# Will this change to a Trainium2 kernel pass its check?

The kernel runs 3 model parts in a row (qwen306, citri, f5) on the 8 cores of one Trainium2 chip. It is written with Tile and Bass and kept as a source tree under src/, which a build step joins into one file. The check builds it, runs it in the instruction-level simulator with the race detector on, and compares the outputs with a reference. The source before the change passes.

## The change

~~~diff
--- a/src/citri/taps.py
+++ b/src/citri/taps.py
@@ -27,14 +27,14 @@
         nc.vector.tensor_copy(w[n + "_bf"], w[n])
     w["squeezed"] = const(f"squeezed{b}", [SQ + 1, 1], BF16)
     nc.vector.memset(w["squeezed"], 1.0)
-def matrices(ctx, b):
-    g, w, n = ctx.nc.gpsimd, ctx.kept[f"citri{b}"], 6
-    w["diag"] = ctx.sb(f"taps_diag{b}", [P, TAPS * KD, P], BF16, plan.DIAG + 7680 * b)
+PIECES = 5
+def matrix(ctx, b, i):
+    w, n = ctx.kept[f"citri{b}"], TAPS * KD // PIECES
+    if i == 0:
+        w["diag"] = ctx.sb(f"taps_diag{b}", [P, TAPS * KD, P], BF16, plan.DIAG + 7680 * b)
     ident = ctx.kept["ident"].unsqueeze(1).to_broadcast([P, n, P])
-    def build(i):
-        taps = w["taps"][:, i : i + n].unsqueeze(2).to_broadcast([P, n, P])
-        return lambda: g.tensor_tensor(w["diag"][:, i : i + n, :], ident, taps, ALU.mult)
-    return [build(i) for i in range(0, TAPS * KD, n)]
+    taps = w["taps"][:, n * i : n * i + n].unsqueeze(2).to_broadcast([P, n, P])
+    ctx.nc.gpsimd.tensor_tensor(w["diag"][:, n * i : n * i + n, :], ident, taps, ALU.mult)
 def biases(ctx, b):
     nc, const, w = ctx.nc, ctx.arena.const, ctx.kept[f"citri{b}"]
     up = [ctx.stream.take(f"cup{b}_{j}") for j in range(3)]
--- a/src/qwen/attention.py
+++ b/src/qwen/attention.py
@@ -63,6 +63,6 @@
             exchange.scatter(self.ctx, self.recv[h], send)
     def steps(self, fill):
         stages = [(2, self.normalize), (0, self.scores), (0, self.shift), (1, self.exponents), (2, self.turn)]
-        stages += [(2, self.evacuate), (3, self.mix), (3, self.store)]
+        stages += [(3, self.evacuate), (5, self.store), (4, self.mix)]
         return pipeline.Pipeline(HEADS * TT, stages, fill)
 
--- a/src/qwen/config.py
+++ b/src/qwen/config.py
@@ -6,5 +6,4 @@
 FRONT, CITRI, HALO = 48, 80, 4
 SPLIT = 384
 OWN = FRONT + CITRI + 2 * HALO
-XCOLS = T + HALO
 
--- a/src/qwen/load.py
+++ b/src/qwen/load.py
@@ -1,4 +1,4 @@
-from src.common.base import ALU, BF16, P
+from src.common.base import ALU, BF16, F32, P
 from src.common.vectors import Columns
 from src.qwen import plan
 from src.qwen.config import HD, KD, TT
@@ -11,11 +11,13 @@
     kept["x"] = []
     for i in range(2):
         tile_of_x(ctx, i, nc.scalar)
-    w = ctx.sb("wqkv", [P, KD, 512], BF16, plan.WQKV)
-    for name, lo, hi in (("q", 0, 256), ("k", 256, 384), ("v", 384, 512)):
-        src = ins[f"qwen306_w_{name}"][:, :].rearrange("(k p) n -> p k n", p=P)
-        nc.sync.dma_start(out=w[:, :, lo:hi], in_=src)
-    kept["vec"] = Columns(ctx, "qwen", ["qwen306_g_a", "qwen306_g_m"], plan.PROB, nc.gpsimd)
+    w = ctx.sb("wqkv", [P, KD * 512], BF16, plan.WQKV)
+    for name, lo, cols in (("q", 0, 256), ("k", 256, 128), ("v", 384, 128)):
+        src = ins[f"qwen306_w_{name}"][:, :].rearrange("(p k) n -> p (k n)", p=P)
+        nc.sync.dma_start(out=w[:, KD * lo : KD * (lo + cols)], in_=src)
+    g_a = ctx.sb("g_a_in", [P, KD], BF16, plan.PROB)
+    nc.gpsimd.dma_start(out=g_a, in_=ins["qwen306_g_a"][:].rearrange("(p k) -> p k", p=P))
+    kept["vec"] = Columns(ctx, "qwen", ["qwen306_g_m"], plan.PROB + 32, nc.gpsimd)
     raw = ctx.sb("trig_raw", [P, 2, TT, HD // 2], BF16, plan.RAW)
     gains = ctx.sb("trig_gain", [P, 2, HD], BF16, plan.RAW + 2048)
     for i, name in enumerate(("qn", "kn")):
@@ -26,11 +28,15 @@
         tile_of_x(ctx, i, nc.sync)
     cos = ctx.sb("cos", [P, TT, 3, HD], BF16, plan.TABLES)
     sin = ctx.sb("sin", [P, TT, 3, HD], BF16, plan.TABLES + 6144)
-    kept.update(wqkv=w, trig_raw=raw, trig_gain=gains, cos=cos, sin=sin)
+    kept.update(wqkv=w, g_a_in=g_a, trig_raw=raw, trig_gain=gains, cos=cos, sin=sin)
 def gain_rows(ctx):
-    w, g = ctx.kept["wqkv"], ctx.kept["vec"]["qwen306_g_a"]
-    for k in range(KD):
-        ctx.nc.vector.tensor_scalar(w[:, k, :], w[:, k, :], g[:, k : k + 1], None, ALU.mult)
+    nc, w, const = ctx.nc, ctx.kept["wqkv"], ctx.arena.const
+    g = const("g_a", [P, KD], F32)
+    nc.vector.tensor_copy(g, ctx.kept["g_a_in"])
+    parts = [w[:, KD * lo : KD * hi].rearrange("p (k n) -> p k n", k=KD) for lo, hi in ((0, 256), (256, 384), (384, 512))]
+    for part in parts:
+        nc.vector.tensor_tensor(part, part, g.unsqueeze(2).to_broadcast(list(part.shape)), ALU.mult)
+    ctx.kept["w_qkv"] = parts
 def tables(ctx, tiles):
     raw, gains, cos, sin = (ctx.kept[n] for n in ("trig_raw", "trig_gain", "cos", "sin"))
     half, n_tiles = HD // 2, tiles.stop - tiles.start
--- a/src/qwen/plan.py
+++ b/src/qwen/plan.py
@@ -4,6 +4,7 @@
 TABLES = WQKV + 8192
 RAW = TABLES + 2 * 6144
 XT = WORK
+OWN_ROWS = XT
 QKT = XT + 16512
 VALS = QKT + 6144
 MIXS = VALS + 2048
--- a/src/qwen/qkv.py
+++ b/src/qwen/qkv.py
@@ -1,13 +1,12 @@
 from src.common import norms, pipeline, turn
 from src.common.base import ACT, ALU, AX, BF16, F32, P, ds
 from src.qwen import plan
-from src.qwen.config import CITRI, EPS, FRONT, HALO, HD, KD, OWN, SCALE, SPLIT, T, TT, XCOLS
+from src.qwen.config import CITRI, EPS, FRONT, HALO, HD, KD, OWN, SCALE, SPLIT, T, TT
 LO, HI = slice(0, HD // 2), slice(HD // 2, HD)
 class Qkv:
     def __init__(self, ctx):
-        self.ctx, nc = ctx, ctx.nc
-        self.xT = ctx.sb("xT", [P, KD, XCOLS + 4], BF16, plan.XT)
-        nc.gpsimd.memset(self.xT[:, :, T:], 0.0)
+        self.ctx = ctx
+        self.xT = ctx.sb("xT", [P, KD, T], BF16, plan.XT)
         self.qkT = ctx.sb("qkT", [P, 3, T], BF16, plan.QKT)
         self.vals = ctx.sb("vals", [P, TT, HD], BF16, plan.VALS)
         self.small = ctx.sb("qk_small", [P, TT, 12], F32, plan.SMALL)
@@ -15,7 +14,7 @@
     def turn_x(self, i):
         t = self.banks["x", i] = self.ctx.bank(f"xturn{i}", [P, KD, P], BF16, i % 2)
         x = self.ctx.kept["x"][i]
-        turn.blocks(self.ctx, t, [x[:, P * k : P * k + P] for k in range(KD)])
+        turn.blocks(self.ctx, t, [x[:, k::KD] for k in range(KD)])
     def evacuate_x(self, i):
         turn.split(self.ctx, self.xT[:, :, P * i : P * i + P], self.banks.pop(("x", i)), 4)
     def square_x(self, i):
@@ -28,9 +27,9 @@
         norms.rsqrt_by_pow(self.ctx, s[:, 3:4], s[:, 1:2])
     def matmuls(self, i):
         ps = self.banks["qkv", i] = self.ctx.bank(f"qkv{i}", [P, 4 * HD], F32, 2 + i % 2)
-        w = self.ctx.kept["wqkv"]
-        for k in range(KD):
-            self.ctx.nc.tensor.matmul(ps, self.xT[:, k, P * i : P * i + P], w[:, k, :], start=k == 0, stop=k == KD - 1)
+        for cols, w in zip((slice(0, 256), slice(256, 384), slice(384, 512)), self.ctx.kept["w_qkv"]):
+            for k in range(KD):
+                self.ctx.nc.tensor.matmul(ps[:, cols], self.xT[:, k, P * i : P * i + P], w[:, k, :], start=k == 0, stop=k == KD - 1)
     def copy_out(self, i):
         nc, ps = self.ctx.nc, self.banks.pop(("qkv", i))
         at = plan.TEMP + (i % plan.TEMP_BUFS) * plan.TEMP_BUF
@@ -70,14 +69,25 @@
         stages = [(4, self.scale), (0, self.turn_x), (1, self.matmuls), (4, self.turn_qk), (2, self.copy_out)]
         stages += [(0, self.evacuate_x), (0, self.square_x), (1, self.x_factor), (2, self.sums)]
         stages += [(2, self.qk_factors), (2, self.rope), (5, self.evacuate_qk)]
-        self.ctx.kept.update(qkT=self.qkT, vals=self.vals, xT=self.xT)
+        self.ctx.kept.update(qkT=self.qkT, vals=self.vals)
         pipeline.run(TT, stages, fill)
+def load_own(ctx):
+    nc, x, me, rows = ctx.nc, ctx.ins["qwen306_x"], ctx.kept["pid_sync"], []
+    for i, (first, n) in enumerate(((me * FRONT, FRONT), (me * CITRI + SPLIT - HALO, CITRI + HALO), (me % 7 * CITRI + SPLIT + CITRI, HALO))):
+        at = plan.OWN_ROWS + 2048 * min(i, 1)
+        if i < 2:
+            tile = ctx.sb(f"x_own{i}", [FRONT, KD * P] if i == 0 else [CITRI + 2 * HALO, KD * P], BF16, at)
+            rows.append(tile)
+        part = tile[:n] if i < 2 else tile[CITRI + HALO :]
+        nc.sync.dma_start(out=part, in_=x[ds(first, n), :])
+    ctx.kept["x_own"] = rows
 def keep_own(ctx):
-    g, xT, me = ctx.nc.gpsimd, ctx.kept["xT"], ctx.kept["pid"]
-    own = ctx.sb("xres", [P, KD, OWN], BF16, plan.XRES)
-    g.tensor_copy(own[:, :, :FRONT], xT[:, :, ds(me * FRONT, FRONT)])
-    g.tensor_copy(own[:, :, FRONT:], xT[:, :, ds(me * CITRI + (SPLIT - HALO), CITRI + 2 * HALO)])
-    left = own[:, :, FRONT : FRONT + HALO]
-    g.tensor_scalar(left, left, ctx.kept["not_first"], None, ALU.mult)
+    nc, own = ctx.nc, ctx.sb("xres", [P, KD, OWN], BF16, plan.XRES)
+    for b, (cols, rows) in enumerate(zip((slice(0, FRONT), slice(FRONT, OWN)), ctx.kept["x_own"])):
+        t = ctx.bank(f"own_turned{b}", [P, KD, rows.shape[0]], BF16, 4 + b)
+        turn.blocks(ctx, t, [rows[:, P * k : P * k + P] for k in range(KD)])
+        nc.scalar.copy(own[:, :, cols], t)
+    for cols, flag in ((slice(FRONT, FRONT + HALO), "not_first"), (slice(OWN - HALO, OWN), "not_last")):
+        nc.vector.tensor_scalar(own[:, :, cols], own[:, :, cols], ctx.kept[flag], None, ALU.mult)
     ctx.kept["xres"] = own
 
--- a/src/schedule.py
+++ b/src/schedule.py
@@ -24,35 +24,38 @@
     arena.close()
 def start(ctx):
     kept = ctx.kept
+    kept["pid_sync"] = ctx.nc.sync.partition_id()
     kept["to_first"] = exchange.ToFirst(ctx)
     consts.first(ctx)
     load.start(ctx)
     consts.build(ctx)
     act.use(ctx, act.EXP)
-    ctx.stream.add(oproj.loads(ctx) + mod.loads(ctx) + mlp.loads(ctx))
+    hidden = mlp.loads(ctx)
+    ctx.stream.add(oproj.loads(ctx) + hidden[:2] + mod.loads(ctx) + hidden[2:])
     ctx.stream.add(citri_ffn.loads(ctx, 0) + citri_ffn.loads(ctx, 1) + prepare.loads(ctx))
     ctx.stream.add(f5_oproj.loads(ctx) + f5_ffn.loads(ctx))
     for b in range(2):
         taps.load(ctx, b)
     mod.load(ctx)
     ctx.stream.start(8)
+    load.gain_rows(ctx)
     kept["vec"].turn(7)
-    load.gain_rows(ctx)
     load.tables(ctx, slice(0, 4))
     consts.flags(ctx)
 def qwen(ctx):
     heads, att = qkv.Qkv(ctx), attention.Attention(ctx)
-    vectors = [lambda: taps.vectors(ctx, 0), lambda: taps.vectors(ctx, 1), lambda: mod.vectors(ctx), lambda: mod.condition(ctx)]
-    steps = att.steps(spread(vectors, 9, 2))
+    steps = att.steps({})
     heads.run(merge({0: [lambda: load.tables(ctx, slice(4, 8))]}, spread([steps.step] * 4, 9)))
-    qkv.keep_own(ctx)
+    qkv.load_own(ctx)
     ctx.stream.start(RING_SLOTS)
     steps.run()
+    qkv.keep_own(ctx)
     prepare.load(ctx)
     oproj.run(ctx, att.recv)
-    build = taps.matrices(ctx, 0) + taps.matrices(ctx, 1)
-    late = {1: [lambda: mod.run(ctx)], 20: [lambda: prepare.widen(ctx)], 22: [lambda: mod.columns(ctx)]}
-    mlp.Mlp(ctx).run(merge(spread(build, 3), late), {1: [lambda: prepare.tables(ctx)]})
+    vectors = [lambda: taps.vectors(ctx, 0), lambda: taps.vectors(ctx, 1), lambda: mod.vectors(ctx), lambda: mod.condition(ctx)]
+    build = [lambda i=i, b=b: taps.matrix(ctx, b, i) for b in range(2) for i in range(taps.PIECES)]
+    late = {5: [lambda: mod.run(ctx)], 20: [lambda: prepare.widen(ctx)], 22: [lambda: mod.columns(ctx)]}
+    mlp.Mlp(ctx).run(merge(spread(vectors, 1), late, spread(build, 7)), {1: [lambda: prepare.tables(ctx)]})
 def citri(ctx):
     def first_wait():
         for work in taps.biases(ctx, 1):
~~~

## Review

The change moves the qwen input path, the owned rows, the attention pipeline order and the start order. Where does src/schedule.py place each step of the qwen phase, and what precedes and follows the moved calls?

~~~text
$ cat -n src/schedule.py | sed -n '1,79p'
1	from src.citri import blocks, taps
2	from src.citri import ffn as citri_ffn
3	from src.citri import output as y1_output
4	from src.common import act, consts, exchange, warm
5	from src.common.arena import RING_SLOTS, Arena
6	from src.common.base import P, BF16, Ctx
7	from src.common.pipeline import merge, spread
8	from src.common.stream import Stream
9	from src.f5 import attention as f5_attention
10	from src.f5 import enter, mod, prepare
11	from src.f5 import ffn as f5_ffn
12	from src.f5 import oproj as f5_oproj
13	from src.f5 import plan as fplan
14	from src.qwen import attention, load, mlp, oproj, output, qkv
15	def run(tc, ins, outs):
16	    arena = Arena(tc)
17	    ctx = Ctx(tc, ins, outs, arena)
18	    ctx.stream = Stream(ctx)
19	    with tc.manual_schedule():
20	        start(ctx)
21	        qwen(ctx)
22	        citri(ctx)
23	        f5(ctx)
24	    arena.close()
25	def start(ctx):
26	    kept = ctx.kept
27	    kept["to_first"] = exchange.ToFirst(ctx)
28	    consts.first(ctx)
29	    load.start(ctx)
30	    consts.build(ctx)
31	    act.use(ctx, act.EXP)
32	    ctx.stream.add(oproj.loads(ctx) + mod.loads(ctx) + mlp.loads(ctx))
33	    ctx.stream.add(citri_ffn.loads(ctx, 0) + citri_ffn.loads(ctx, 1) + prepare.loads(ctx))
34	    ctx.stream.add(f5_oproj.loads(ctx) + f5_ffn.loads(ctx))
35	    for b in range(2):
36	        taps.load(ctx, b)
37	    mod.load(ctx)
38	    ctx.stream.start(8)
39	    kept["vec"].turn(7)
40	    load.gain_rows(ctx)
41	    load.tables(ctx, slice(0, 4))
42	    consts.flags(ctx)
43	def qwen(ctx):
44	    heads, att = qkv.Qkv(ctx), attention.Attention(ctx)
45	    vectors = [lambda: taps.vectors(ctx, 0), lambda: taps.vectors(ctx, 1), lambda: mod.vectors(ctx), lambda: mod.condition(ctx)]
46	    steps = att.steps(spread(vectors, 9, 2))
47	    heads.run(merge({0: [lambda: load.tables(ctx, slice(4, 8))]}, spread([steps.step] * 4, 9)))
48	    qkv.keep_own(ctx)
49	    ctx.stream.start(RING_SLOTS)
50	    steps.run()
51	    prepare.load(ctx)
52	    oproj.run(ctx, att.recv)
53	    build = taps.matrices(ctx, 0) + taps.matrices(ctx, 1)
54	    late = {1: [lambda: mod.run(ctx)], 20: [lambda: prepare.widen(ctx)], 22: [lambda: mod.columns(ctx)]}
55	    mlp.Mlp(ctx).run(merge(spread(build, 3), late), {1: [lambda: prepare.tables(ctx)]})
56	def citri(ctx):
57	    def first_wait():
58	        for work in taps.biases(ctx, 1):
59	            work()
60	    def second_wait():
61	        output.run(ctx)
62	        prepare.weights(ctx)
63	        prepare.up_bias(ctx)
64	    blocks.first(ctx, ctx.kept["y0T"][:, :6, 48:], first_wait)
65	    blocks.second(ctx, second_wait)
66	def f5(ctx):
67	    kept = ctx.kept
68	    enter.run(ctx)
69	    y1_output.run(ctx)
70	    warm.matmuls(ctx, 12, 7)
71	    heads = f5_attention.Attention(ctx)
72	    enter.residual(ctx)
73	    send = heads.run()
74	    base = f5_oproj.gate_base(ctx, "f5_x1", kept["mod"][2], kept["f5_xr"], kept["f5"]["b_o"])
75	    recv = ctx.sb("f5_mix_recv", [P, 8, 64], BF16, fplan.MIXR)
76	    exchange.scatter(ctx, recv, send.rearrange("p (s t) -> p s t", s=8))
77	    warm.matmuls(ctx, 8, 7)
78	    kept["to_first"].store()
79	    f5_ffn.output(ctx, f5_ffn.Ffn(ctx, *f5_oproj.run(ctx, recv, base)).run())
~~~

XT starts at WORK, and the new OWN_ROWS equals XT, so the owned rows land on the xT tile after heads.run. How does src/common/arena.py place tiles and banks, and how does it order tiles at the same offset?

~~~text
$ cat -n src/common/arena.py | sed -n '1,37p'
1	from contextlib import ExitStack
2	from concourse import mybir
3	BANK = 2048
4	RING_SLOT, RING_SLOTS = 8192, 13
5	RING = 0
6	LATE = RING + 8 * RING_SLOT
7	CONST = RING + RING_SLOT * RING_SLOTS
8	CONST_BYTES = 10240
9	WORK = CONST + CONST_BYTES
10	LIMIT = 192 * 1024
11	def nbytes(shape, dtype):
12	    size = mybir.dt.size(dtype)
13	    for n in shape[1:]:
14	        size *= n
15	    return size
16	class Arena:
17	    def __init__(self, tc):
18	        self.tc, self.stack = tc, ExitStack()
19	        self.sbuf = self.stack.enter_context(tc.sbuf_pool(name="arena", bufs=1))
20	        self.psum = self.stack.enter_context(tc.psum_pool(name="banks", bufs=1))
21	        self.const_at = CONST
22	        self.count = 0
23	    def close(self):
24	        self.stack.close()
25	    def tag(self):
26	        self.count += 1
27	        return f"t{self.count}"
28	    def sb(self, name, shape, dtype, at):
29	        assert at % 32 == 0 and at + nbytes(shape, dtype) <= LIMIT, (name, at)
30	        return self.sbuf.tile(list(shape), dtype, name=name, tag=self.tag(), offset=at)
31	    def const(self, name, shape, dtype):
32	        at = self.const_at
33	        self.const_at += -(-nbytes(shape, dtype) // 32) * 32
34	        assert self.const_at <= CONST + CONST_BYTES, name
35	        return self.sb(name, shape, dtype, at)
36	    def bank(self, name, shape, dtype, bank):
37	        return self.psum.tile(list(shape), dtype, name=name, tag=self.tag(), offset=bank * BANK)
~~~

The arena gives each tile its own tag and an explicit offset; ordering of tiles at one offset is not in those lines. Which pages in docs explain releases, overlapping offsets and manual scheduling?

~~~text
$ grep -rnE 'offset=|overlap|manual_schedule|manual schedule|release' docs
(library or docs, not printed)
~~~

It pointed to docs/trainium-docs/programming-models/02-tile.md, lines 29 to 61, where hand-placed tiles may overlap and first writes get waits. What exactly do those lines and the following ones promise about displaced tiles and the point of displacement?

~~~text
$ cat -n docs/trainium-docs/programming-models/02-tile.md | sed -n '36,112p'
(library or docs, not printed)
~~~

The page says the first write of a hand-placed tile waits for the last use of tiles written earlier on its bytes. Hazards: OWN_ROWS on xT, the attention stage lags, stream order against takes, late vectors. Which buffers and banks do the reordered stages of src/qwen/attention.py rotate?

~~~text
$ cat -n src/qwen/attention.py | sed -n '1,67p'
1	from src.common import exchange, pipeline, softmax, turn
2	from src.common.base import BF16, F32, P
3	from src.qwen import plan
4	from src.qwen.config import CITRI, FRONT, HALO, HEADS, OWN, SPLIT, TT
5	FIRST, END = FRONT + HALO, FRONT + HALO + CITRI
6	GROUPS = [(0, SPLIT)] + [(SPLIT + 2 * CITRI * g, SPLIT + 2 * CITRI * (g + 1)) for g in range(4)]
7	class Attention:
8	    def __init__(self, ctx):
9	        self.ctx, self.kept = ctx, ctx.kept
10	        self.small = ctx.sb("att_small", [P, HEADS * TT, 4], F32, plan.SMALL + 512)
11	        self.s, self.prob, self.turned, self.pt, self.banks, self.recv = {}, {}, {}, {}, {}, []
12	        self.send = [ctx.sb(f"mix_send{h}", [P, 8, OWN], BF16, plan.MIXS + 2176 * h) for h in range(HEADS)]
13	        for send in self.send:
14	            ctx.nc.gpsimd.memset(send[:, 0, FRONT:FIRST], 0.0)
15	            ctx.nc.gpsimd.memset(send[:, 7, END:], 0.0)
16	    def scores(self, n):
17	        nc, qkT = self.ctx.nc, self.kept["qkT"]
18	        h, i = divmod(n, TT)
19	        wide = P * (i + 1)
20	        s = self.s[n] = self.ctx.bank(f"s{n}", [P, wide], F32, 2 * (n % 2))
21	        for lo in range(0, wide, 512):
22	            hi = min(wide, lo + 512)
23	            nc.tensor.matmul(s[:, lo:hi], qkT[:, h, P * i : P * i + P], qkT[:, 2, lo:hi], start=True, stop=hi < wide)
24	        nc.tensor.matmul(s[:, wide - P :], self.kept["ident"], self.kept["causal"], start=False, stop=True)
25	    def shift(self, n):
26	        softmax.shift(self.ctx, self.s[n], self.small[:, n])
27	    def exponents(self, n):
28	        s = self.s.pop(n)
29	        self.prob[n] = self.ctx.sb(f"p{n}", list(s.shape), BF16, plan.PROB + (n % plan.PROB_BUFS) * 2048)
30	        softmax.exponents(self.ctx, self.prob[n], s, self.small[:, n])
31	    def normalize(self, n):
32	        softmax.normalize(self.ctx, self.prob[n], self.small[:, n])
33	    def turn(self, n):
34	        prob, blocks = self.prob.pop(n), n % TT + 1
35	        self.turned[n] = self.ctx.bank(f"pturn{n}", [P, blocks, P], BF16, 4 + n % 2)
36	        turn.blocks(self.ctx, self.turned[n], [prob[:, P * j : P * j + P] for j in range(blocks)])
37	    def evacuate(self, n):
38	        blocks = n % TT + 1
39	        self.pt[n] = self.ctx.sb(f"pt{n}", [P, blocks, P], BF16, plan.PT + (n % plan.PT_BUFS) * 2048)
40	        turn.evacuate(self.ctx, True, self.pt[n], self.turned.pop(n))
41	    def mix(self, n):
42	        (h, i), pt = divmod(n, TT), self.pt.pop(n)
43	        for g, (lo, hi) in enumerate(GROUPS):
44	            first, last = max(lo, P * i), min(hi, P * i + P)
45	            if first >= last:
46	                continue
47	            if lo >= P * i:
48	                self.banks[g] = self.ctx.bank(f"mix{h}_{g}", [P, hi - lo], F32, 6 + g % 2)
49	            for j in range(i + 1):
50	                out, rhs = self.banks[g][:, first - lo : last - lo], pt[:, j, first - P * i : last - P * i]
51	                self.ctx.nc.tensor.matmul(out, self.kept["vals"][:, j, :], rhs, start=j == 0, stop=j == i)
52	    def store(self, n):
53	        (h, i), copy = divmod(n, TT), self.ctx.nc.vector.tensor_copy
54	        send = self.send[h]
55	        for g, (lo, hi) in enumerate(GROUPS):
56	            if P * i < hi <= P * i + P:
57	                part = send[:, :, :FRONT] if g == 0 else send[:, 2 * g - 2 : 2 * g, FIRST:END]
58	                copy(part, self.banks.pop(g).rearrange("p (s a) -> p s a", a=part.shape[2]))
59	        if i == TT - 1:
60	            copy(send[:, 1:, FRONT:FIRST], send[:, :7, END - HALO : END])
61	            copy(send[:, :7, END:], send[:, 1:, FIRST : FIRST + HALO])
62	            self.recv.append(self.ctx.sb(f"mix_recv{h}", [P, 8, OWN], BF16, plan.MIXR + 2176 * h))
63	            exchange.scatter(self.ctx, self.recv[h], send)
64	    def steps(self, fill):
65	        stages = [(2, self.normalize), (0, self.scores), (0, self.shift), (1, self.exponents), (2, self.turn)]
66	        stages += [(2, self.evacuate), (3, self.mix), (3, self.store)]
67	        return pipeline.Pipeline(HEADS * TT, stages, fill)
~~~

How do the lag and the list position of a stage decide program order, and how do spread and merge assign the fill work to steps?

~~~text
$ cat -n src/common/pipeline.py | sed -n '1,25p'
1	class Pipeline:
2	    def __init__(self, count, stages, fill=None):
3	        self.count, self.stages, self.fill, self.next = count, stages, fill or {}, 0
4	        self.steps = count + max(lag for lag, _ in stages)
5	    def step(self):
6	        if self.next < self.steps:
7	            for lag, stage in self.stages:
8	                if 0 <= self.next - lag < self.count:
9	                    stage(self.next - lag)
10	            for other in self.fill.get(self.next, ()):
11	                other()
12	            self.next += 1
13	    def run(self):
14	        while self.next < self.steps:
15	            self.step()
16	def run(count, stages, fill=None):
17	    Pipeline(count, stages, fill).run()
18	def spread(work, first, step=1, each=1):
19	    return {first + step * (i // each): work[i : i + each] for i in range(0, len(work), each)}
20	def merge(*fills):
21	    out = {}
22	    for fill in fills:
23	        for step, work in fill.items():
24	            out.setdefault(step, []).extend(work)
25	    return out
~~~

The new order puts store of n before mix of n+1 exactly as before, turned is read one step after turn with banks 4 and 5, and pt is read within 3 buffers, so that hazard closes on attention.py 29 to 67. In load.py the old layout is (k p); the change uses (p k) on both w and g_a and x[:, k::KD] on x, so feature p*KD+k meets in all three. For the late vectors, what does turn of Columns in src/common/vectors.py wait on?

~~~text
$ cat -n src/common/vectors.py | sed -n '1,24p'
1	from src.common.base import BF16, F32, P
2	class Columns:
3	    def __init__(self, ctx, name, names, rows_at, queue=None):
4	        n, self.ctx, self.name, self.where, self.cols = 0, ctx, name, {}, None
5	        parts = []
6	        for v in names:
7	            ap = ctx.ins[v]
8	            flat = ap[:] if len(ap.shape) == 1 else ap[:, :].flatten()
9	            count = flat.shape[0] // P
10	            parts.append((flat.rearrange("(k p) -> k p", p=P), n, count))
11	            self.where[v] = slice(n, n + count)
12	            n += count
13	        assert n <= P
14	        self.rows = ctx.sb(name + "_rows", [n, P], BF16, rows_at)
15	        for src, first, count in parts:
16	            (queue or ctx.nc.sync).dma_start(out=self.rows[first : first + count, :], in_=src)
17	    def turn(self, bank):
18	        n = self.rows.shape[0]
19	        turned = self.ctx.bank(self.name + "_turned", [P, n], BF16, bank)
20	        self.ctx.nc.tensor.transpose(turned, self.rows, self.ctx.kept["ident"][:n, :n])
21	        self.cols = self.ctx.arena.const(self.name + "_cols", [P, n], F32)
22	        self.ctx.nc.vector.tensor_copy(self.cols, turned)
23	    def __getitem__(self, v):
24	        return self.cols[:, self.where[v]]
~~~

The stream order changed, with two hidden loads moved ahead of the mod loads. How does src/common/stream.py tie slots, queue and takes together?

~~~text
$ cat -n src/common/stream.py | sed -n '1,32p'
1	from src.common.arena import RING, RING_SLOT, RING_SLOTS
2	from src.common.base import BF16
3	class Stream:
4	    def __init__(self, ctx):
5	        self.ctx, self.loads, self.next, self.tiles, self.open, self.slots = ctx, [], 0, {}, [], RING_SLOTS
6	    def add(self, loads):
7	        self.loads += loads
8	    def start(self, slots=None):
9	        self.slots = slots or self.slots
10	        while self.next < len(self.loads) and len(self.open) < self.slots:
11	            key, shape, parts = self.loads[self.next]
12	            at = RING + RING_SLOT * (self.next % RING_SLOTS)
13	            tile = self.ctx.sb(f"w_{key}", shape, BF16, at)
14	            for src, cols in parts:
15	                self.ctx.nc.sync.dma_start(out=tile if cols is None else tile[:, :, cols], in_=src)
16	            self.tiles[key] = tile
17	            self.open.append(key)
18	            self.next += 1
19	    def take(self, key):
20	        return self.tiles[key]
21	    def done(self, key):
22	        assert self.open[0] == key, (self.open[0], key)
23	        self.open.pop(0)
24	        self.start()
25	def row_blocks(key, weight, rows):
26	    src = weight[:, :].rearrange("(k p) n -> p k n", p=128)
27	    count, cols = src.shape[1] // rows, src.shape[2]
28	    return [(f"{key}{j}", [128, rows, cols], [(src[:, rows * j : rows * j + rows, :], None)]) for j in range(count)]
29	def column_blocks(key, weight, width):
30	    src = weight[:, :].rearrange("(k p) n -> p k n", p=128)
31	    rows, count = src.shape[1], src.shape[2] // width
32	    return [(f"{key}{j}", [128, rows, width], [(src[:, :, width * j : width * j + width], None)]) for j in range(count)]
~~~

stream.py line 22 asserts that done meets the head of the open list, so the done order in the mlp and mod work must equal the new load order. In which step does src/qwen/mlp.py take and finish each hidden load, and which banks and bytes does it use?

~~~text
$ cat -n src/qwen/mlp.py | sed -n '1,54p'
1	from src.common import pipeline
2	from src.common.base import ACT, ALU, BF16, F32, P
3	from src.common.stream import column_blocks, row_blocks
4	from src.qwen import oproj, plan
5	from src.qwen.config import FT, KD, OWN
6	GROUPS = ((6, 7, 0), (1, 2, 3), (4, 5))
7	def loads(ctx):
8	    gate, up = (column_blocks(f"q{n}", ctx.ins[f"qwen306_w_{n}"], 512) for n in ("gate", "up"))
9	    return [x for pair in zip(gate, up) for x in pair] + row_blocks("qdown", ctx.ins["qwen306_w_down"], 4)
10	class Mlp:
11	    def __init__(self, ctx):
12	        self.ctx, self.banks, self.both, self.act = ctx, {}, {}, {}
13	        self.hid = ctx.sb("hid", [P, FT, OWN], BF16, plan.HID)
14	    def matmuls(self, m):
15	        nc, xg, stream, j = self.ctx.nc, self.ctx.kept["xg"], self.ctx.stream, m // 4
16	        ps = self.banks[m] = self.ctx.bank(f"gate_up{m}", [P, 2, OWN], F32, 4 + m % 4)
17	        cols = slice(P * (m % 4), P * (m % 4) + P)
18	        for i, w in enumerate((stream.take(f"qgate{j}"), stream.take(f"qup{j}"))):
19	            for k in range(KD):
20	                nc.tensor.matmul(ps[:, i, :], w[:, k, cols], xg[:, k, :], start=k == 0, stop=k == KD - 1)
21	        if m == 0:
22	            oproj.factor(self.ctx)
23	        if m % 4 == 3:
24	            stream.done(f"qgate{j}")
25	            stream.done(f"qup{j}")
26	    def scale(self, m):
27	        rstd, at = self.ctx.kept["rstd_m"], plan.GATE + plan.GATE_BUF * (m % 4)
28	        both = self.both[m] = self.ctx.sb(f"gate_up_n{m}", [P, 2, OWN], F32, at)
29	        self.ctx.nc.vector.tensor_tensor(both, self.banks.pop(m), rstd.unsqueeze(1).to_broadcast([P, 2, OWN]), ALU.mult)
30	    def activate(self, m):
31	        act = self.act[m] = self.ctx.sb(f"act{m}", [P, OWN], F32, plan.GATE + plan.GATE_BUF * (m % 4) + 1088)
32	        self.ctx.nc.scalar.activation(act, self.both[m][:, 0, :], ACT.Silu)
33	    def multiply(self, m):
34	        self.ctx.nc.vector.tensor_tensor(self.hid[:, m, :], self.act.pop(m), self.both.pop(m)[:, 1, :], ALU.mult)
35	    def down(self, b):
36	        nc, down = self.ctx.nc, [self.ctx.stream.take(f"qdown{j}") for j in range(FT // 4)]
37	        ps = self.banks[b] = self.ctx.bank(f"down{b}", [P, len(GROUPS[b]), OWN], F32, b)
38	        for i, n in enumerate(GROUPS[b]):
39	            for m in range(FT):
40	                lhs = down[m // 4][:, m % 4, P * n : P * n + P]
41	                nc.tensor.matmul(ps[:, i, :], lhs, self.hid[:, m, :], start=m == 0, stop=m == FT - 1)
42	    def add(self, b):
43	        tiles, ps, kept = GROUPS[b], self.banks.pop(b), self.ctx.kept
44	        cuts = [i for i in range(len(tiles)) if i == 0 or tiles[i] != tiles[i - 1] + 1] + [len(tiles)]
45	        for i, j in zip(cuts, cuts[1:]):
46	            sl = slice(tiles[i], tiles[i] + j - i)
47	            self.ctx.nc.vector.tensor_tensor(kept["y0T"][:, sl], ps[:, i:j], kept["x1"][:, sl], ALU.add)
48	    def run(self, fill, fill_down):
49	        stages = [(0, self.matmuls), (1, self.scale), (1, self.activate), (2, self.multiply)]
50	        pipeline.run(FT, stages, fill)
51	        self.ctx.kept["y0T"] = self.ctx.sb("y0T", [P, KD, OWN], BF16, plan.Y0)
52	        pipeline.run(len(GROUPS), [(0, self.down), (1, self.add)], fill_down)
53	        for j in range(FT // 4):
54	            self.ctx.stream.done(f"qdown{j}")
~~~

mod.run moves from fill step 1 to fill step 5, and mod.vectors and mod.condition move into the mlp. What does src/f5/mod.py load, finish, read and write, and in which banks?

~~~text
$ cat -n src/f5/mod.py | sed -n '1,42p'
1	from src.common import exchange
2	from src.common.base import ACT, ALU, BF16, F32, P
3	from src.common.stream import row_blocks
4	from src.common.vectors import Columns
5	from src.f5 import plan
6	from src.f5.config import KD
7	NAMES = ("cond", "b_mod", "b_q", "b_k", "b_v", "b_o", "b_up", "b_down")
8	def load(ctx):
9	    ctx.kept["f5_cols"] = Columns(ctx, "f5", [f"f5_{n}" for n in NAMES], plan.ROWS)
10	def vectors(ctx):
11	    cols = ctx.kept["f5_cols"]
12	    cols.turn(7)
13	    ctx.kept["f5"] = {n: cols[f"f5_{n}"] for n in NAMES}
14	def loads(ctx):
15	    return row_blocks("mod", ctx.ins["f5_w_mod"], 4)
16	def condition(ctx):
17	    nc, cond, const = ctx.nc, ctx.kept["f5"]["cond"], ctx.arena.const
18	    t = const("silu_t", [P, KD], F32)
19	    nc.scalar.activation(t, cond, ACT.Tanh, scale=0.5)
20	    nc.vector.tensor_scalar(t, t, 0.5, 0.5, ALU.mult, ALU.add)
21	    silu = const("silu", [P, KD], BF16)
22	    nc.vector.tensor_tensor(silu, t, cond, ALU.mult)
23	    ctx.kept["silu"] = silu
24	def run(ctx):
25	    nc, vec, const, silu = ctx.nc, ctx.kept["f5"], ctx.arena.const, ctx.kept["silu"]
26	    ps = ctx.bank("mod_own", [P, 6], F32, 7)
27	    w = [ctx.stream.take(f"mod{j}") for j in range(2)]
28	    for m in range(6):
29	        for k in range(KD):
30	            lhs = w[k // 4][:, k % 4, P * m : P * m + P]
31	            nc.tensor.matmul(ps[:, m : m + 1], lhs, silu[:, k : k + 1], start=k == 0, stop=k == KD - 1)
32	    for j in range(2):
33	        ctx.stream.done(f"mod{j}")
34	    mine = const("mod_mine", [P, 6], F32)
35	    nc.vector.tensor_tensor(mine, ps, vec["b_mod"], ALU.add)
36	    every = ctx.kept["mod_every"] = const("mod_every", [P, 8, 6], F32)
37	    exchange.gather(ctx, every, mine)
38	def columns(ctx):
39	    flat = ctx.kept["mod_every"].rearrange("p r m -> p (r m)")
40	    mod = ctx.kept["mod"] = [flat[:, 8 * j : 8 * j + 8] for j in range(6)]
41	    for j in (1, 4):
42	        ctx.nc.vector.tensor_scalar(mod[j], mod[j], 1.0, None, ALU.add)
~~~

mlp.py line 16 puts gate_up3 in bank 7 at step 3 and scale reads it at step 4, while spread(vectors, 1) places mod.vectors, with its bank 7 turn, at step 3 between them. Which other users of bank 7 does src have?

~~~text
$ grep -rnE '\.bank\(|\.turn\(|to_first|manual_schedule' src
src/citri/squeeze.py:13:    ps = ctx.bank(f"squeezed{b}", [1, SQ], F32, 7)
src/citri/squeeze.py:23:    total = ctx.bank(f"sq_total{b}", [SQ, 1], F32, 7)
src/citri/squeeze.py:26:    ex = ctx.bank(f"excited{b}", [P, KD], F32, 6)
src/citri/output.py:7:    t = ctx.bank("y1_turned", [OWN, KD, P], BF16, 2)
src/citri/output.py:11:    ctx.kept["to_first"].send(ctx.outs[1], [T, D], [(0, OWN, mine.rearrange("t k d -> t (k d)"))])
src/citri/conv.py:8:        u = ctx.bank(f"conv_{name}{half}", [P, 3, width], F32, bank)
src/citri/conv.py:22:    row = ctx.bank("conv_mean0", [1, width], F32, 6)
src/citri/conv.py:42:    mean = ctx.bank(f"mean_{name}", [P, width], F32, 6)
src/citri/conv.py:54:    var = ctx.bank(f"ln_var_{name}", [P, width], F32, 6)
src/citri/taps.py:20:    w["cols"].turn(7)
src/citri/taps.py:41:    ps = ctx.bank(f"c_bias{b}", [P, FT + 1], F32, 7)
src/citri/ffn.py:14:        self.out = [ctx.bank(f"c_down{b}_{half}", [P, 3, width], F32, 4 + half) for half in range(2)]
src/citri/ffn.py:17:        ps = self.banks[m] = self.ctx.bank(f"c_up{self.b}_{m}", [P, self.width], F32, m % 4)
src/qwen/output.py:8:        t = ctx.bank(f"y0_{name}_turned", [n, KD, P], BF16, 2 + b)
src/qwen/output.py:13:    ctx.kept["to_first"].send(ctx.outs[0], [T, D], parts)
src/qwen/mlp.py:16:        ps = self.banks[m] = self.ctx.bank(f"gate_up{m}", [P, 2, OWN], F32, 4 + m % 4)
src/qwen/mlp.py:37:        ps = self.banks[b] = self.ctx.bank(f"down{b}", [P, len(GROUPS[b]), OWN], F32, b)
src/qwen/attention.py:20:        s = self.s[n] = self.ctx.bank(f"s{n}", [P, wide], F32, 2 * (n % 2))
src/qwen/attention.py:35:        self.turned[n] = self.ctx.bank(f"pturn{n}", [P, blocks, P], BF16, 4 + n % 2)
src/qwen/attention.py:48:                self.banks[g] = self.ctx.bank(f"mix{h}_{g}", [P, hi - lo], F32, 6 + g % 2)
src/qwen/qkv.py:16:        t = self.banks["x", i] = self.ctx.bank(f"xturn{i}", [P, KD, P], BF16, i % 2)
src/qwen/qkv.py:30:        ps = self.banks["qkv", i] = self.ctx.bank(f"qkv{i}", [P, 4 * HD], F32, 2 + i % 2)
src/qwen/qkv.py:64:        t = self.banks["t", i] = self.ctx.bank(f"qkturn{i}", [P, 3, P], BF16, 4 + i % 2)
src/qwen/oproj.py:16:    banks = [ctx.bank(f"attn_out{b}", [P, len(g), OWN], F32, b) for b, g in enumerate(GROUPS)]
src/qwen/oproj.py:37:    total = ctx.bank("x1_total", [P, OWN], F32, 3)
src/schedule.py:19:    with tc.manual_schedule():
src/schedule.py:27:    kept["to_first"] = exchange.ToFirst(ctx)
src/schedule.py:39:    kept["vec"].turn(7)
src/schedule.py:78:    kept["to_first"].store()
src/common/warm.py:5:    out = ctx.bank(f"warm{ctx.kept['warmed']}", [P, 4, P], F32, bank)
src/common/base.py:14:        return self.arena.bank(name, shape, dtype, bank)
src/common/vectors.py:19:        turned = self.ctx.bank(self.name + "_turned", [P, n], BF16, bank)
src/f5/mod.py:12:    cols.turn(7)
src/f5/mod.py:26:    ps = ctx.bank("mod_own", [P, 6], F32, 7)
src/f5/attention.py:9:    qk = [ctx.bank(f"f5_qk{i}", [P, T], F32, i) for i in range(2)]
src/f5/attention.py:10:    vs = ctx.bank("f5_v_sum", [P, TT, P], F32, 4)
src/f5/attention.py:34:    swapped = ctx.bank(f"f5_swap{i}", [P, T], F32, 2 + i)
src/f5/attention.py:45:        self.mix_bank = ctx.bank("f5_mix", [P, T], F32, 6)
src/f5/attention.py:52:        s = self.s[n] = self.ctx.bank(f"f5_s{n}", [P, T], F32, n % 4)
src/f5/attention.py:63:        self.turned[n] = self.ctx.bank(f"f5_pturn{n}", [P, TT, P], BF16, 4 + n % 2)
(51 lines in all)
~~~

The grep printed 40 of 51 lines; among those, the bank 7 users in the mlp's gate and up steps are mlp.py 16 with m % 4 equal to 3, vectors.py 19 by taps.py 20 and mod.py 12, and mod.py 26. Where in docs/trainium-docs/programming-models/02-tile.md, the page read before, does the manual schedule section say whether engine order equals traced order and what a cycle does?

~~~text
$ grep -rnE '[Mm]anual.schedule|[Dd]eadlock|traced order' docs/trainium-docs/programming-models/02-tile.md
(library or docs, not printed)
~~~

02-tile.md lines 184 and 206 say that inside a manual_schedule region without engines= every engine issues in written order, and that there an instruction in need of a pool slot that is freed only by a later instruction of its own engine stops the compile as a deadlock. Worked through: at mlp step 3 the PE writes gate_up3 in bank 7, fill then turns f5 rows in bank 7, and scale reads gate_up3 at step 4. Does the build stop on that order?

## Verdict

1. The change moves the four vector jobs from attention to mlp fill steps 1 to 4; mod.vectors gets step 3. It also changes layouts, stage lags, owned rows and stream order.
2. Attention: store(n) still precedes mix(n+1); turned and pt rotate safely (attention.py 29 to 67).
3. Stream: done runs qgate0 and qup0 at step 3, mod0 and mod1 at step 5, matching the new load order (mlp.py 23 to 25, mod.py 32, stream.py 22).
4. OWN_ROWS lies on xT, last read by matmuls inside heads.run; Tile adds the wait (02-tile.md 48). The p*KD+k order agrees in w, g_a and x.
5. Before, mod.run, a bank 7 job, ran at mlp fill step 1, before gate_up3 existed.
6. Now pipeline.py 5 to 12 runs matmuls(3) at step 3, writing gate_up3 in bank 4 + 3 = 7 (mlp.py 16), then mod.vectors, whose transpose writes f5_turned in bank 7 (mod.py 12, vectors.py 19 to 22). Only step 4 runs scale(3), the vector read of gate_up3 (mlp.py 29).
7. The transpose waits for scale(3). On the vector engine tensor_copy of f5_turned stands ahead of scale(3) and waits for the transpose. manual_schedule keeps written order (02-tile.md 184, 206), so the cycle never resolves. This weighs most: deadlock.

Forecast: deadlock.

## The check

~~~text
tile_stack_qwen306_citri_f5.py: 38 modules, 1393 lines
E   concourse.bass_interp.DeadlockException: Deadlock detected!
E   Tile f5_turned_1480 (needed by I-1481, InstMatmult from src/common/vectors.py:20) is waiting for a slot of tag 't245' of pool 'banks' (bufs=1); live tiles on the bytes of that tag's free slots: gate_up3_1454.
E   Tile w_qdown1_1582 (needed by I-1583, InstDMACopy from src/common/stream.py:15) is waiting for a slot of tag 't256' of pool 'arena' (bufs=1); live tiles on the bytes of that tag's free slots: w_mod0_201.
E   If tiles on the same bytes must be live at the same time, give one of them other bytes, for example with offset= or a larger ring window.
Core 0 deadlocked waiting for tile slot f5_turned_1480 (space=PSUM, bytes=262144, tag=Some("t245_banks_98")) in I-1481
Core 0 deadlocked waiting for tile slot w_qdown1_1582 (space=SB, bytes=1048576, tag=Some("t256_arena_95")) in I-1583
(cores stuck: [0]; every core's waits and its program are in check.log)
1 failed
~~~

## Finding the cause

The build stopped as forecast: f5_turned waits for bank bytes held by gate_up3, and w_qdown1 waits behind it for w_mod0. mod.condition, with its Tanh, now runs after act.use(SILU) in the mlp. What does src/common list for act.use tables?

~~~text
$ grep -rnE 'act\.use|ACT\.Tanh|^[A-Z_]+ ?[,=].*|def use|load_act|ACT\.Silu' src/common/act.py
1:EXP = "exp_and_others"
2:LN_EXP = "natural_log_exp_and_others"
3:SILU = "silu_and_others"
4:GELU = "gelu_apprx_tanh_and_others"
5:def use(ctx, name):
6:    ctx.nc.scalar.preload_act_table_set(name)
~~~

Whether Tanh belongs to the table in force at mlp steps 1 to 4 also depends on the uses elsewhere. Which lines of src call act.use or ACT.Tanh?

~~~text
$ grep -rnE 'act\.use|ACT\.Tanh|ACT\.Silu|tables?_?id|def use' src
src/citri/squeeze.py:30:    nc.scalar.activation(t, ex, ACT.Tanh, scale=0.5)
src/citri/conv.py:51:    act.use(ctx, act.LN_EXP)
src/citri/ffn.py:23:            act.use(self.ctx, act.GELU)
src/qwen/mlp.py:32:        self.ctx.nc.scalar.activation(act, self.both[m][:, 0, :], ACT.Silu)
src/qwen/oproj.py:28:    act.use(ctx, act.LN_EXP)
src/qwen/oproj.py:41:    act.use(ctx, act.SILU)
src/schedule.py:32:    act.use(ctx, act.EXP)
src/common/act.py:5:def use(ctx, name):
src/f5/mod.py:19:    nc.scalar.activation(t, cond, ACT.Tanh, scale=0.5)
src/f5/oproj.py:53:    act.use(ctx, act.GELU)
~~~

act.py lists four tables, oproj.py 41 puts SILU in force before mlp step 1, and mod.py 19 is a Tanh that now follows it. Does a page in docs say whether silu_and_others holds Tanh?

~~~text
$ grep -rnE 'silu_and_others|preload_act_table_set' docs
(nothing)
~~~

The search of docs for silu_and_others and preload_act_table_set printed nothing. Does lib/concourse name the contents of that set?

~~~text
$ grep -rnE 'silu_and_others|preload_act_table_set|act_table_set' lib/concourse
(library or docs, not printed)
~~~

It pointed to lib/concourse/act_sets.py line 427 and to lib/concourse/bass_core_rust.pyi line 488. Which functions does the silu set hold in act_sets.py around line 427, and is Tanh one of them?

~~~text
$ cat -n lib/concourse/act_sets.py | sed -n '415,450p'
(library or docs, not printed)
~~~

act_sets.py lines 426 to 430 list tanh in the silu set, so mod.condition may follow act.use(SILU). Worked through: fills with bank 7 turns must avoid mlp step 3, and steps 0 to 2 are free. Does starting the vector jobs at step 0 end the cycle?

The message names f5_turned, from vectors.py line 20, waiting for the bank bytes that gate_up3 holds. The change put spread(vectors, 1) into the mlp fill, so mod.vectors, the third job, runs at step 3. At that step matmuls(3) has just written gate_up3 in bank 4 + 3 = 7 (mlp.py 16), and scale(3) reads it only at step 4 (mlp.py 29). The transpose therefore waits for scale(3), while the copy of f5_turned stands ahead of scale(3) on the vector engine in written order. The wait of w_qdown1 for w_mod0 follows from it: mod.run, at step 5, stands behind the stuck transpose on the PE. Starting at step 0 puts the three bank 7 turns at steps 0, 1 and 2, before gate_up3; mod.condition, which uses no bank, gets step 3.

~~~diff
--- a/src/schedule.py
+++ b/src/schedule.py
@@ -55,7 +55,7 @@
     vectors = [lambda: taps.vectors(ctx, 0), lambda: taps.vectors(ctx, 1), lambda: mod.vectors(ctx), lambda: mod.condition(ctx)]
     build = [lambda i=i, b=b: taps.matrix(ctx, b, i) for b in range(2) for i in range(taps.PIECES)]
     late = {5: [lambda: mod.run(ctx)], 20: [lambda: prepare.widen(ctx)], 22: [lambda: mod.columns(ctx)]}
-    mlp.Mlp(ctx).run(merge(spread(vectors, 1), late, spread(build, 7)), {1: [lambda: prepare.tables(ctx)]})
+    mlp.Mlp(ctx).run(merge(spread(vectors, 0), late, spread(build, 7)), {1: [lambda: prepare.tables(ctx)]})
 def citri(ctx):
     def first_wait():
         for work in taps.biases(ctx, 1):
~~~

The build should order f5_turned before gate_up3 and mod_own between scale(3) and matmuls(7), so both named waits end. The check then likely passes; the remaining doubt is the queue order inside the collectives, whose library code was not read.

~~~text
tile_stack_qwen306_citri_f5.py: 38 modules, 1393 lines
Relative error of output 0 in the simulator: 2.975e-03
Relative error of output 1 in the simulator: 3.545e-03
Relative error of output 2 in the simulator: 4.466e-03
1 passed
~~~

## Why

The change put the vector jobs into the mlp fill from step 1, so mod.vectors came at step 3. There matmuls(3) had just written gate_up3 into bank 7, and scale(3) reads it at step 4. The transpose into f5_turned, also in bank 7, waited for that read, while the vector copy of f5_turned stood ahead of scale(3) in written order and waited for the transpose. The build stopped with f5_turned waiting for bytes of gate_up3, and w_qdown1 for those of w_mod0. Changing spread(vectors, 1) to spread(vectors, 0) in src/schedule.py, and nothing else, passed, though it moved all four vector jobs together. In these runs, bank 7 fill work in the mlp held where no gate_up tile in bank 7 awaited its scale, and failed at step 3, where gate_up3 did.

Read before the verdict: src/schedule.py:1-79, src/common/arena.py:1-37, docs/trainium-docs/programming-models/02-tile.md:36-112, src/qwen/attention.py:1-67, src/common/pipeline.py:1-25, src/common/vectors.py:1-24, src/common/stream.py:1-32, src/qwen/mlp.py:1-54, src/f5/mod.py:1-42.
